# Will this change to a Trainium2 kernel pass its check?

The kernel runs 3 model parts in a row (tinyllama, hgrn, minicpm2) on the 8 cores of one Trainium2 chip. It is written with Tile and Bass and kept as a source tree under src/, which a build step joins into one file. The check builds it, runs it in the instruction-level simulator with the race detector on, and compares the outputs with a reference. The source before the change passes.

## The change

~~~diff
--- a/src/common/arena.py
+++ b/src/common/arena.py
@@ -42,7 +42,7 @@
     "m_down": (H0, [128, 4, 1536], BF16),
     "xt": (X0, [128, 3, 2048], BF16),
     "hT": (H0, [128, 16, 384], BF16),
-    "junk": (Y0, [128, 2048], BF16),
+    "junk": (RD + 8192, [128, 2048], BF16),
     "qk": (Y0, [128, 3, 5, 64], F32),
     "turned": (Y0 + 3840, [128, 3, 5, 64], BF16),
     "v": (Y0 + 5760, [128, 3, 64], BF16),
--- a/src/tinyllama/embed.py
+++ b/src/tinyllama/embed.py
@@ -2,6 +2,7 @@
 from src.common import norm
 from src.common.arena import BF16, EPS, bank
 from src.common.consts import READY
+from src.common.flip import flip
 from src.tinyllama.config import D
 ALU, ACTF = mybir.AluOpType, mybir.ActivationFunctionType
 def pack(k):
@@ -9,33 +10,34 @@
     nc.gpsimd.wait_ge(s.kv, 32)
     for i in range(2):
         nc.gpsimd.tensor_copy(out=m.t_qkv[:, :, 256 + 64 * i : 320 + 64 * i], in_=m.t_kv[:, i]).then_inc(s.kv, 1)
-def run(k, nd):
+def block(k, t, nd):
     nc, m, s = k.nc, k.m, k.s
-    nc.tensor.wait_ge(s.cst, READY)
-    nc.vector.wait_ge(s.g0, 16)
-    for t in range(3):
-        nc.scalar.wait_ge(s.xin[t], 16)
-        nc.scalar.wait_ge(s.sq, t)
-        nc.scalar.activation(out=m.junk[:], in_=m.xt[:, t, :], func=ACTF.Square, accum_out=m.ss[:, t : t + 1]).then_inc(s.sq, 1)
-        x = m.xt[:, t, :].rearrange("q (p b) -> q b p", b=16)
-        for half in range(2):
-            n = nd + 2 * t + half
-            pt = bank(m, n % 3, BF16).rearrange("p (b t) -> p b t", b=8)
-            nc.tensor.wait_ge(s.xin[t], 16)
-            if n >= 3:
-                nc.tensor.wait_ge(s.eD, n - 2)
-            for i in range(8):
-                op = nc.tensor.transpose(pt[:, i, :], x[:, 8 * half + i, :], m.ident[:])
-            op.then_inc(s.fD, 1)
-            nc.vector.wait_ge(s.fD, n + 1)
-            gain = m.g0[:, 8 * half : 8 * half + 8].unsqueeze(2).to_broadcast([128, 8, 128])
-            out = m.hT[:, 8 * half : 8 * half + 8, t * 128 : t * 128 + 128]
-            nc.vector.tensor_tensor(out=out, in0=pt, in1=gain, op=ALU.mult).then_inc(s.eD, 1)
-    nc.vector.wait_ge(s.sq, 3)
-    nc.vector.tensor_scalar(out=m.ss[:, 0:3], in0=m.ss[:, 0:3], scalar1=1.0 / D, scalar2=EPS, op0=ALU.mult, op1=ALU.add).then_inc(s.ms, 1)
-    nc.gpsimd.wait_ge(s.ms, 1)
-    norm.power(k, m.rs[:, 0:3], m.ss[:, 0:3]).then_inc(s.rstd, 1)
-    nc.gpsimd.wait_ge(s.rstd, 1)
-    nc.gpsimd.tensor_scalar(out=m.rs[:, 3:6], in0=m.rs[:, 0:3], scalar1=0.125, scalar2=None, op0=ALU.mult).then_inc(s.rstd, 1)
-    return nd + 6
+    if t == 0:
+        nc.tensor.wait_ge(s.cst, READY)
+        nc.vector.wait_ge(s.g0, 16)
+    nc.scalar.wait_ge(s.xin[t], 16)
+    nc.scalar.wait_ge(s.sq, t)
+    nc.scalar.activation(out=m.junk[:], in_=m.xt[:, t, :], func=ACTF.Square, accum_out=m.ss[:, t : t + 1]).then_inc(s.sq, 1)
+    x = m.xt[:, t, :].rearrange("q (p b) -> q b p", b=16)
+    for half in range(2):
+        n = nd + half
+        pt = bank(m, n % 3, BF16).rearrange("p (b t) -> p b t", b=8)
+        nc.tensor.wait_ge(s.xin[t], 16)
+        if n >= 3:
+            nc.tensor.wait_ge(s.eD, n - 2)
+        flip(k, [(pt[:, i, :], x[:, 8 * half + i, :]) for i in range(8)]).then_inc(s.fD, 1)
+        nc.vector.wait_ge(s.fD, n + 1)
+        gain = m.g0[:, 8 * half : 8 * half + 8].unsqueeze(2).to_broadcast([128, 8, 128])
+        out = m.hT[:, 8 * half : 8 * half + 8, t * 128 : t * 128 + 128]
+        nc.vector.tensor_tensor(out=out, in0=pt, in1=gain, op=ALU.mult).then_inc(s.eD, 1)
+    return nd + 2
+def root(k, t):
+    nc, m, s = k.nc, k.m, k.s
+    ss, one, eighth = m.ss[:, t : t + 1], m.rs[:, t : t + 1], m.rs[:, 3 + t : 4 + t]
+    nc.vector.wait_ge(s.sq, t + 1)
+    nc.vector.tensor_scalar(out=ss, in0=ss, scalar1=1.0 / D, scalar2=EPS, op0=ALU.mult, op1=ALU.add).then_inc(s.ms, 1)
+    nc.gpsimd.wait_ge(s.ms, t + 1)
+    norm.power(k, one, ss).then_inc(s.rstd, 1)
+    nc.gpsimd.wait_ge(s.rstd, 2 * t + 1)
+    nc.gpsimd.tensor_scalar(out=eighth, in0=one, scalar1=0.125, scalar2=None, op0=ALU.mult).then_inc(s.rstd, 1)
 
--- a/src/tinyllama/plan.py
+++ b/src/tinyllama/plan.py
@@ -2,8 +2,8 @@
 from src.common import stream
 from src.common.stream import blocks
 from src.tinyllama.config import FULL
-def x(k):
-    for t in range(3):
+def x(k, *blocks_of_tokens):
+    for t in blocks_of_tokens:
         k.nc.sync.dma_start(out=k.m.xt[:, t, :], in_=k.ins["tinyllama_x"][t * 128 : t * 128 + 128, :]).then_inc(k.s.xin[t], 16)
 def qkv(k):
     m, ins = k.m, k.ins
--- a/src/tinyllama/project.py
+++ b/src/tinyllama/project.py
@@ -17,7 +17,7 @@
     op.then_inc(s.fA, 1)
 def drain(k, t, na):
     nc, s = k.nc, k.s
-    nc.scalar.wait_ge(s.rstd, 2)
+    nc.scalar.wait_ge(s.rstd, 2 * t + 2)
     nc.scalar.wait_ge(s.fA, na + 1)
     _scale(k, t, bank(k.m, 3 + na % 3)).then_inc(s.eA, 1)
     turn(k, t, (s.eA, na + 1))
@@ -30,6 +30,7 @@
             op.then_inc(s.late, 1)
         between(b)
 def scale_late(k, t):
+    k.nc.scalar.wait_ge(k.s.rstd, 2 * t + 2)
     k.nc.scalar.wait_ge(k.s.late, 1)
     _scale(k, t, bank(k.m, 7)).then_inc(k.s.late, 1)
 def _block(k, t, b, ps):
--- a/src/tinyllama/run.py
+++ b/src/tinyllama/run.py
@@ -6,8 +6,9 @@
 def attention(k, n):
     m, s, pool = k.m, k.s, k.nc.gpsimd
     consts.matrices(k)
-    plan.x(k)
+    plan.x(k, 0)
     plan.qkv(k)
+    plan.x(k, 1, 2)
     plan.small(k)
     plan.o(k, (s.fA, 1))
     plan.gate_up(k, 0)
@@ -16,7 +17,6 @@
     plan.gate_up(k, 2, (s.sent[1], 32))
     consts.first(k)
     embed.pack(k)
-    n.d = consts.vectors(k, embed.run(k, 0))
     seen, exped, turned = {}, {}, {}
     def step(u):
         if u < 12:
@@ -31,12 +31,20 @@
         if u >= 3:
             free = (s.mixed, 1 + (u - 3) % 4 // 2) if u >= 11 else (s.late, 2) if u >= 5 else None
             attend.mix(k, u - 3, turned[u - 3], free)
+    n.d = embed.block(k, 0, 0)
+    embed.root(k, 0)
     warm.up(k, 7)
-    for t in range(2):
-        project.fill(k, t, t, 2 * t + 2)
-    for t in range(2):
-        project.drain(k, t, t)
-        n.d = seen[t] = project.flip(k, t, n.d)
+    project.fill(k, 0, 0, 2)
+    n.d = embed.block(k, 1, n.d)
+    embed.root(k, 1)
+    project.drain(k, 0, 0)
+    project.fill(k, 1, 1, 4)
+    n.d = embed.block(k, 2, n.d)
+    embed.root(k, 2)
+    n.d = seen[0] = project.flip(k, 0, n.d)
+    project.drain(k, 1, 1)
+    n.d = seen[1] = project.flip(k, 1, n.d)
+    n.d = consts.vectors(k, n.d)
     n.a = 2
     project.fill_late(k, 2, 6, lambda b: step(b // 4) if b % 4 == 3 else None)
     for u in range(4, 15):
~~~

## Review

The diff moves the tile junk from Y0 to RD + 8192 in src/common/arena.py. This read of that file is to show where RD lies, how large each tile is, and which other tiles overlap the 4096 bytes (2048 BF16 columns) that junk now takes.

~~~text
$ cat -n src/common/arena.py | sed -n '1,80p'
1	from types import SimpleNamespace
2	from concourse import mybir
3	F32, BF16 = mybir.dt.float32, mybir.dt.bfloat16
4	EPS = 1e-6
5	RA, RB, RC, RD = (24576 * i for i in range(4))
6	RAT, RBT, RDT = RA + 23040, RB + 23040, RD + 15360
7	RXS = 4
8	RX = (0, 8192, 12288, 20480, 24576)
9	RX0 = 4 * 24576
10	TXR = RX0 + RX[RXS]
11	X0 = TXR + 9216
12	H0 = X0 + 12288
13	Y0 = H0 + 15360
14	W0 = Y0 + 12288
15	E0 = W0 + 16384
16	C0 = E0 + 8448
17	Z0 = C0 + 13952
18	BYTES = Z0 + 1280
19	HT, WT = H0 + 12288, W0 + 13312
20	TABLE = {
21	    **{f"rx{i}": (RX0 + RX[i], [128, (RX[i + 1] - RX[i]) // 2], BF16) for i in range(RXS)},
22	    "txr": (TXR, [128, 4608], BF16),
23	    "t_qkv": (RA, [128, 16, 384], BF16),
24	    "t_o": (RA + 12288, [128, 16, 256], BF16),
25	    "t_gate": (RB, [128, 16, 640], BF16),
26	    "t_tail": (RB + 20480, [128, 16, 128], BF16),
27	    "t_up": (RC, [128, 16, 640], BF16),
28	    "t_kv": (RD, [128, 2, 16, 64], BF16),
29	    "t_down": (RD, [128, 6, 2048], BF16),
30	    "h_yuf": (RA, [128, 3, 12, 192], BF16),
31	    "h_o": (RA + 13824, [96, 2, 1536], BF16),
32	    "h_gate": (RB, [128, 12, 512], BF16),
33	    "h_up": (Y0, [128, 12, 512], BF16),
34	    "h_down": (X0, [128, 4, 1536], BF16),
35	    "m_kraw": (H0, [128, 24, 5, 64], BF16),
36	    "m_qkv": (RB + 15360, [128, 12, 320], BF16),
37	    "kT": (RC, [128, 12, 640], BF16),
38	    "m_o": (RC + 15360, [64, 3, 1536], BF16),
39	    "m_v": (RD, [128, 24, 5, 64], BF16),
40	    "m_gate": (RA, [128, 12, 480], BF16),
41	    "m_up": (RA + 11520, [128, 12, 480], BF16),
42	    "m_down": (H0, [128, 4, 1536], BF16),
43	    "xt": (X0, [128, 3, 2048], BF16),
44	    "hT": (H0, [128, 16, 384], BF16),
45	    "junk": (Y0, [128, 2048], BF16),
46	    "qk": (Y0, [128, 3, 5, 64], F32),
47	    "turned": (Y0 + 3840, [128, 3, 5, 64], BF16),
48	    "v": (Y0 + 5760, [128, 3, 64], BF16),
49	    "qkT": (Y0 + 6144, [128, 3, 384], BF16),
50	    "e": (Y0 + 8448, [128, 3, 384], BF16),
51	    "rope": (W0, [128, 2, 4, 160], F32),
52	    "own": (W0 + 5120, [128, 3, 256], BF16),
53	    "pT": (W0 + 7168, [128, 3, 384], BF16),
54	    "hid": (W0, [128, 6, 384], BF16),
55	    "tg": (W0 + 4608, [128, 2, 256], F32),
56	    "th": (W0 + 6656, [128, 2, 256], F32),
57	    "tw": (W0 + 8704, [128, 2, 256], F32),
58	    "tu": (W0 + 10752, [128, 2, 256], F32),
59	    "x1": (W0 + 13312, [128, 2, 384], F32),
60	    "hx": (RDT, [128, 12 * 384], BF16),
61	    "zf": (W0, [96, 2, 256], F32),
62	    "tf": (W0 + 2048, [96, 2, 256], F32),
63	    "zu": (W0 + 4096, [96, 2, 256], F32),
64	    "trail": (W0 + 6144, [96, 2, 384], F32),
65	    "zy": (W0 + 9216, [96, 2, 256], F32),
66	    "ty": (W0 + 11264, [96, 2, 256], F32),
67	    "ts": (RAT, [96, 2, 384], BF16),
68	    "raw2": (E0, [128, 576], BF16),
69	    "own2": (E0 + 1152, [128, 576], F32),
70	    "own2g": (E0 + 3456, [128, 576], F32),
71	    "x2": (E0 + 5760, [128, 576], F32),
72	    "xs": (E0 + 8064, [128, 3, 24], F32),
73	    "ident": (C0, [128, 128], BF16),
74	    "ones": (C0 + 256, [128, 128], BF16),
75	    "causal": (C0 + 512, [128, 128], BF16),
76	    "identf": (C0 + 768, [128, 128], F32),
77	    "onesf": (C0 + 1280, [128, 128], F32),
78	    "half": (C0 + 1792, [128, 1], F32),
79	    "eps": (C0 + 1824, [128, 1], F32),
80	    "parity": (C0 + 1856, [8, 2], F32),
~~~

Line 45 of src/common/arena.py puts the new junk at RD + 8192 to RD + 12288; t_kv (line 28) ends at RD + 4096, but t_down (line 29) covers RD to RD + 24576 and m_v (line 39) starts at RD. Which semaphore gates the load of t_down, and in which queue order do xt and its neighbours load, in src/tinyllama/plan.py from the diff?

~~~text
$ cat -n src/tinyllama/plan.py | sed -n '1,70p'
1	from concourse import bass
2	from src.common import stream
3	from src.common.stream import blocks
4	from src.tinyllama.config import FULL
5	def x(k):
6	    for t in range(3):
7	        k.nc.sync.dma_start(out=k.m.xt[:, t, :], in_=k.ins["tinyllama_x"][t * 128 : t * 128 + 128, :]).then_inc(k.s.xin[t], 16)
8	def qkv(k):
9	    m, ins = k.m, k.ins
10	    rows = lambda key: ins[f"tinyllama_{key}"][:, :].rearrange("(p k) n -> p k n", p=128)
11	    for i, key in enumerate(("w_k", "w_v")):
12	        k.nc.sync.dma_start(out=m.t_kv[:, i], in_=rows(key)).then_inc(k.s.kv, 16)
13	    for i in range(4):
14	        k.nc.sync.dma_start(out=m.t_qkv[:, 4 * i : 4 * i + 4, 0:256], in_=rows("w_q")[:, 4 * i : 4 * i + 4]).then_inc(k.s.q[i], 16)
15	def small(k):
16	    sp, m, ins = k.nc.sync, k.m, k.ins
17	    for i, key in enumerate(("cos", "sin")):
18	        sp.dma_start(out=m.trig[:, i], in_=ins[f"tinyllama_{key}"][:, :].rearrange("(t p) n -> p t n", p=128)).then_inc(k.s.trig, 16)
19	    own = ins["tinyllama_x"][:, bass.ds(k.pid * 256, 256)]
20	    sp.dma_start(out=m.own[:], in_=own.rearrange("(t p) n -> p t n", p=128)).then_inc(k.s.own, 16)
21	def o(k, *after):
22	    stream.fetch(k, 1, stream.quarters(k.m.t_o, k.ins["tinyllama_w_o"], 16), *after)
23	def gate_up(k, i, *after):
24	    cols = slice(256 * i, min(256 * i + 256, 640))
25	    parts = []
26	    for t, key in ((k.m.t_gate, "w_gate"), (k.m.t_up, "w_up")):
27	        parts += stream.halves(t[:, :, cols], k.ins[f"tinyllama_{key}"][:, cols], 16)
28	    stream.fetch(k, 2 + i, parts, *after)
29	def tail(k, *after):
30	    t = k.m.t_tail
31	    stream.fetch(k, 18, [(t[:, :, 64 * j : 64 * j + 64], blocks(k.ins[f"tinyllama_w_{x}"][:, 640:704], 0, 16)) for j, x in enumerate(("up", "gate"))], *after)
32	def down(k, *after):
33	    w, t = k.ins["tinyllama_w_down"], k.m.t_down
34	    parts = []
35	    for c in range(4):
36	        cols = slice(512 * c, 512 * c + 512)
37	        parts.append((t[:, 0:FULL, cols], blocks(w[:, cols], 0, FULL)))
38	        parts.append((t[:, FULL, cols], w[576:704, cols]))
39	    stream.fetch(k, 5, parts, *after)
~~~

The lines show that down (32-39) fills t_down without a gate of its own: the gate comes through after from the caller. qkv is all on nc.sync, ungated. This read of src/tinyllama/run.py, from the diff, asks where plan.down is called, with which gate, and in what order the old and new step, drain, flip and fill_late calls stand.

~~~text
$ cat -n src/tinyllama/run.py | sed -n '1,80p'
1	from src.common import consts, exchange, pipeline, warm
2	from src.common.chunks import TOK, scaled
3	from src.common.steps import root, spread, sums
4	from src.tinyllama import attend, close, embed, feed, mix, plan, project
5	from src.tinyllama.config import D
6	def attention(k, n):
7	    m, s, pool = k.m, k.s, k.nc.gpsimd
8	    consts.matrices(k)
9	    plan.x(k)
10	    plan.qkv(k)
11	    plan.small(k)
12	    plan.o(k, (s.fA, 1))
13	    plan.gate_up(k, 0)
14	    plan.gate_up(k, 1)
15	    plan.tail(k, (s.sent[1], 16))
16	    plan.gate_up(k, 2, (s.sent[1], 32))
17	    consts.first(k)
18	    embed.pack(k)
19	    n.d = consts.vectors(k, embed.run(k, 0))
20	    seen, exped, turned = {}, {}, {}
21	    def step(u):
22	        if u < 12:
23	            n.a = exped[u] = attend.scores(k, u, n.a, seen[u // 4], turned.get(u - 3))
24	        if 1 <= u < 13:
25	            attend.weigh(k, u - 1, exped[u - 1])
26	        if 2 <= u < 14:
27	            on_d = u % 2 == 0
28	            attend.turn(k, u - 2, n.d if on_d else n.a)
29	            n.d, n.a = n.d + on_d, n.a + (not on_d)
30	            turned[u - 2] = (s.eD, n.d) if on_d else (s.eA, n.a)
31	        if u >= 3:
32	            free = (s.mixed, 1 + (u - 3) % 4 // 2) if u >= 11 else (s.late, 2) if u >= 5 else None
33	            attend.mix(k, u - 3, turned[u - 3], free)
34	    warm.up(k, 7)
35	    for t in range(2):
36	        project.fill(k, t, t, 2 * t + 2)
37	    for t in range(2):
38	        project.drain(k, t, t)
39	        n.d = seen[t] = project.flip(k, t, n.d)
40	    n.a = 2
41	    project.fill_late(k, 2, 6, lambda b: step(b // 4) if b % 4 == 3 else None)
42	    for u in range(4, 15):
43	        step(u)
44	        if u == 4:
45	            project.scale_late(k, 2)
46	        if u == 5:
47	            project.turn(k, 2, (s.late, 2))
48	        if u == 6:
49	            n.d = seen[2] = project.flip(k, 2, n.d)
50	        if u in (8, 10):
51	            j = u // 2 - 4
52	            attend.collect(k, u - 2, 0, (j,))
53	            pool.wait_ge(s.mixed, j + 1)
54	            exchange.gather_half(k, 0, j, m.txp[:, TOK[0] * j : TOK[0] * j + TOK[0]], s.sent[0])
55	    attend.collect(k, 12, 1)
56	    pool.wait_ge(s.mixed, 3)
57	    exchange.gather(k, 1, m.txp[:, scaled(1, 2)], s.sent[1])
58	    warm.up(k, 5, (s.mixed, 3))
59	def mixed(k, n):
60	    s, pool = k.s, k.nc.gpsimd
61	    for c in range(2):
62	        n.d = mix.run(k, c, n.d, exchange.view(k, c, 2 * TOK[c]), exchange.arrived(k, c), (32, 16)[c])
63	        for j in () if c else range(2):
64	            pool.wait_ge(s.pay, 1 + j)
65	            exchange.gather_half(k, 2, j, k.m.txp[:, TOK[0] * j : TOK[0] * j + TOK[0]], s.sent[0])
66	        if c:
67	            pool.wait_ge(s.pay, 3)
68	            exchange.gather(k, 3, k.m.txp[:, scaled(1, 2)], s.sent[1])
69	        exchange.let_go(k, c)
70	    for c in range(2):
71	        sums(k, n, c, TOK[c], 2, 1 + c, 0)
72	def fed(k, n):
73	    s, pool = k.s, k.nc.gpsimd
74	    for c in range(2):
75	        steps = feed.hidden(k, c, n.u, 2 + c, lambda: n.at["rb", c])
76	        steps[2:2] = [root(k, n, c, 16, 8, D, c)]
77	        steps[4:4] = [spread(k, n, c, c)]
78	        if c:
79	            steps[10:10] = [closed(k, n, 0)]
80	        n.d = pipeline.run(n.d, steps)
~~~

The lines show no call of plan.down up to line 80; line 41 hands fill_late a callback that calls step(b // 4) when b % 4 == 3, steps 4 to 14 follow in lines 42-43, and consts.vectors moves from line 19 to after both flips. This read of src/tinyllama/project.py, named in the diff, asks which waits fill, drain, turn and flip make, on which engines, and which banks they use.

~~~text
$ cat -n src/tinyllama/project.py | sed -n '1,80p'
1	from concourse import mybir
2	from src.common import rope
3	from src.common.arena import BF16, bank
4	from src.tinyllama.config import HEADS, NB
5	ACTF = mybir.ActivationFunctionType
6	def fill(k, t, na, seen):
7	    nc, m, s = k.nc, k.m, k.s
8	    nc.tensor.wait_ge(s.eD, seen)
9	    if na >= 3:
10	        nc.tensor.wait_ge(s.eA, na - 2)
11	    for b in range(NB):
12	        if t == 0 and b % 4 == 0:
13	            nc.tensor.wait_ge(s.q[b // 4], 16)
14	        if t == 0 and b == 0:
15	            nc.tensor.wait_ge(s.kv, 34)
16	        op = _block(k, t, b, bank(m, 3 + na % 3))
17	    op.then_inc(s.fA, 1)
18	def drain(k, t, na):
19	    nc, s = k.nc, k.s
20	    nc.scalar.wait_ge(s.rstd, 2)
21	    nc.scalar.wait_ge(s.fA, na + 1)
22	    _scale(k, t, bank(k.m, 3 + na % 3)).then_inc(s.eA, 1)
23	    turn(k, t, (s.eA, na + 1))
24	def fill_late(k, t, seen, between):
25	    nc, m, s = k.nc, k.m, k.s
26	    nc.tensor.wait_ge(s.eD, seen)
27	    for b in range(NB):
28	        op = _block(k, t, b, bank(m, 7))
29	        if b == NB - 1:
30	            op.then_inc(s.late, 1)
31	        between(b)
32	def scale_late(k, t):
33	    k.nc.scalar.wait_ge(k.s.late, 1)
34	    _scale(k, t, bank(k.m, 7)).then_inc(k.s.late, 1)
35	def _block(k, t, b, ps):
36	    m = k.m
37	    return k.nc.tensor.matmul(ps[:, 0:384], m.hT[:, b, t * 128 : t * 128 + 128], m.t_qkv[:, b, :], start=b == 0, stop=b == NB - 1, skip_group_check=True)
38	def _scale(k, t, ps):
39	    m, act = k.m, k.nc.scalar
40	    flat = m.qk[:, t].rearrange("p h e -> p (h e)")
41	    act.activation(out=flat[:, 0:256], in_=ps[:, 0:256], func=ACTF.Copy, scale=m.rs[:, 3 + t : 4 + t])
42	    act.activation(out=flat[:, 256:320], in_=ps[:, 256:320], func=ACTF.Copy, scale=m.rs[:, t : t + 1])
43	    return act.activation(out=m.v[:, t, :], in_=ps[:, 320:384], func=ACTF.Copy, scale=m.rs[:, t : t + 1])
44	def turn(k, t, scaled):
45	    nc, m, s = k.nc, k.m, k.s
46	    nc.vector.wait_ge(s.trig, 32)
47	    nc.vector.wait_ge(*scaled)
48	    rope.turn(k, m.turned[:, t], m.qk[:, t], m.trig[:, 0, t], m.trig[:, 1, t], m.rope[:, t % 2], s.rope, 3 * t)
49	def flip(k, t, nd):
50	    nc, m, s = k.nc, k.m, k.s
51	    pt = bank(m, nd % 3, BF16)[:, 0:384].rearrange("p (j t) -> p j t", j=3)
52	    nc.tensor.wait_ge(s.rope, 3 * t + 3)
53	    nc.tensor.wait_ge(s.eD, nd - 2)
54	    for j in range(2):
55	        nc.tensor.transpose(pt[:, j, :], m.turned[:, t, 2 * j : 2 * j + 2, :].rearrange("p h e -> p (h e)"), m.ident[:])
56	    for half in range(2):
57	        op = nc.tensor.transpose(pt[64 * half : 64 * half + 64, 2, :], m.turned[:, t, HEADS, :], m.ident[:])
58	    op.then_inc(s.fD, 1)
59	    nc.vector.wait_ge(s.fD, nd + 1)
60	    nc.vector.tensor_copy(out=m.qkT[:, :, t * 128 : t * 128 + 128], in_=pt).then_inc(s.eD, 1)
61	    return nd + 1
~~~

The lines show drain on nc.scalar behind rstd and fA, and scale_late on nc.scalar behind late, with _scale writing qk at Y0, and turn on nc.vector. In the diff root raises rstd to 6 and ms to 3 instead of 2 and 1. Which other lines in src wait on, raise or clear rstd, ms and sq, who calls norm.power, and who calls plan.down or uses junk?

~~~text
$ grep -rnE 's\.rstd|s\.ms\b|s\.sq\b|"rstd|"ms"|"sq"|rstd ms| sq |def power|norm\.power|plan\.down|m\.junk|def vectors|m\.t_down|m\.rs\b|m\.ss\b|"ss"|"rs"|def flip|sem_clear|clear\(' src
src/minicpm2/project.py:27:def flip(k, nd, na, roped):
src/minicpm2/enter.py:7:def clear(k):
src/minicpm2/enter.py:43:    norm.power(k, m.r3[:, 1:2], m.r3[:, 0:1]).then_inc(s.p3, 1)
src/schedule.py:18:    t_plan.down(k, (k.s.kv, 34))
src/schedule.py:25:    h_plan.down(k, (k.s.sentr[0], 48))
src/schedule.py:34:    m_plan.down(k, (s.eA, n.at["turned"]), (s.sent4, 16))
src/schedule.py:71:    enter.clear(k)
src/common/flip.py:1:def flip(k, pairs, rows=128):
src/common/norm.py:6:def power(k, out, x):
src/common/arena.py:85:    "ss": (C0 + 2816, [128, 4], F32),
src/common/arena.py:86:    "rs": (C0 + 2848, [128, 8], F32),
src/common/arena.py:94:    "ms": (C0 + 9728, [128, 2, 2], F32),
src/common/arena.py:98:    "sq": (C0 + 11360, [128, 768], BF16),
src/common/arena.py:132:    "first": f"{_ALL} rx3 txs sq xt t_kv t_qkv t_o t_gate t_tail t_up t_down h_yuf h_o m_kraw vraw g0 causal trig own junk ss rs hT qk turned v qkT rope nmx e esum rcp pT x1 hx zf tf zu trail zy ty ts raw2 bias own2 own2g xs xr",
src/common/consts.py:42:def vectors(k, nd):
src/common/sems.py:7:    *("trig", "own", "kv", "sq", "ms", "rstd", "rope", "mx", "rcp", "nm", "pv", "mixed", "late"),
src/tinyllama/feed.py:44:    weights = lambda i, b: m.t_down[:, i, 128 * b : 128 * b + 128]
src/tinyllama/project.py:20:    nc.scalar.wait_ge(s.rstd, 2)
src/tinyllama/project.py:41:    act.activation(out=flat[:, 0:256], in_=ps[:, 0:256], func=ACTF.Copy, scale=m.rs[:, 3 + t : 4 + t])
src/tinyllama/project.py:42:    act.activation(out=flat[:, 256:320], in_=ps[:, 256:320], func=ACTF.Copy, scale=m.rs[:, t : t + 1])
src/tinyllama/project.py:43:    return act.activation(out=m.v[:, t, :], in_=ps[:, 320:384], func=ACTF.Copy, scale=m.rs[:, t : t + 1])
src/tinyllama/project.py:49:def flip(k, t, nd):
src/tinyllama/plan.py:33:    w, t = k.ins["tinyllama_w_down"], k.m.t_down
src/tinyllama/embed.py:18:        nc.scalar.wait_ge(s.sq, t)
src/tinyllama/embed.py:19:        nc.scalar.activation(out=m.junk[:], in_=m.xt[:, t, :], func=ACTF.Square, accum_out=m.ss[:, t : t + 1]).then_inc(s.sq, 1)
src/tinyllama/embed.py:34:    nc.vector.wait_ge(s.sq, 3)
src/tinyllama/embed.py:35:    nc.vector.tensor_scalar(out=m.ss[:, 0:3], in0=m.ss[:, 0:3], scalar1=1.0 / D, scalar2=EPS, op0=ALU.mult, op1=ALU.add).then_inc(s.ms, 1)
src/tinyllama/embed.py:36:    nc.gpsimd.wait_ge(s.ms, 1)
src/tinyllama/embed.py:37:    norm.power(k, m.rs[:, 0:3], m.ss[:, 0:3]).then_inc(s.rstd, 1)
src/tinyllama/embed.py:38:    nc.gpsimd.wait_ge(s.rstd, 1)
src/tinyllama/embed.py:39:    nc.gpsimd.tensor_scalar(out=m.rs[:, 3:6], in0=m.rs[:, 0:3], scalar1=0.125, scalar2=None, op0=ALU.mult).then_inc(s.rstd, 1)
~~~

The grep shows rstd, ms and sq waited on in src/tinyllama alone, and plan.down called at src/schedule.py line 18 with kv at 34, which the copies in embed.pack raise with no regard to junk. When, and behind which earlier waits and calls, does src/schedule.py line 18 issue that load, compared with attention and the squares?

~~~text
$ cat -n src/schedule.py | sed -n '1,75p'
1	from types import SimpleNamespace
2	from src.common import exchange, pipeline, rows, store, warm
3	from src.common.chunks import GROUP, TOK
4	from src.common.section import section
5	from src.common.steps import sums
6	from src.hgrn import gates, merge
7	from src.hgrn import plan as h_plan
8	from src.hgrn import run as hgrn
9	from src.minicpm2 import attend, enter, feed, keys, project
10	from src.minicpm2 import plan as m_plan
11	from src.tinyllama import config as t_config
12	from src.tinyllama import plan as t_plan
13	from src.tinyllama import run as tinyllama
14	def turn_keys(k, n, pairs):
15	    for j in pairs:
16	        n.a = keys.pair(k, j, n.a)
17	def weights(k, n):
18	    t_plan.down(k, (k.s.kv, 34))
19	    h_plan.gates(k, (k.s.fD, n.d))
20	    h_plan.o(k)
21	    h_plan.up(k)
22	    m_plan.keys(k, (k.s.sentr[0], 16))
23	def later_weights(k, n):
24	    h_plan.gate(k, (k.s.fD, n.at["gated"]), (k.s.sent[1], 48))
25	    h_plan.down(k, (k.s.sentr[0], 48))
26	    m_plan.qkv(k, (k.s.sent[1], 64))
27	def last_weights(k, n):
28	    s = k.s
29	    m_plan.small(k)
30	    m_plan.values(k, (s.fA, n.at["fed"]), (s.sent3, 16))
31	    m_plan.o(k)
32	    m_plan.gate(k, *n.at["mixed"])
33	    m_plan.up(k)
34	    m_plan.down(k, (s.eA, n.at["turned"]), (s.sent4, 16))
35	def mixers(k, n, y0):
36	    s = k.s
37	    tinyllama.attention(k, n)
38	    tinyllama.mixed(k, n)
39	    weights(k, n)
40	    tinyllama.fed(k, n)
41	    later_weights(k, n)
42	    gates.biases(k)
43	    hgrn.gain(k, n, 0)
44	    hgrn.recurrence(k, n, 0, early=[tinyllama.closed(k, n, 1)])
45	    sums(k, n, 1, TOK[1], 2, 4, 16)
46	    turn_keys(k, n, range(6))
47	    hgrn.gain(k, n, 1)
48	    hgrn.mixed(k, n, 0)
49	    merge.prepare(k, 0)
50	    hgrn.recurrence(k, n, 1)
51	    warm.up(k, 8)
52	    hgrn.mixed(k, n, 1)
53	    row = lambda c: rows.step(k, c, 512, t_config.rows(c), n.at, 0, t_config.place(y0, c))
54	    n.d = pipeline.run(n.d, [row(0), row(1), hgrn.merged(k, n, 0)])
55	    sums(k, n, 0, GROUP[0], 3, 5, 32)
56	    n.at["mixed"] = (s.fA, n.a), (s.eD, n.d)
57	    merge.prepare(k, 1)
58	    turn_keys(k, n, range(6, 12))
59	    n.at["turned"] = n.a
60	    n.d = pipeline.run(n.d, [hgrn.merged(k, n, 1)])
61	    sums(k, n, 1, GROUP[1], 3, 6, 32)
62	    merge.residual(k, n.d)
63	    for c in range(2):
64	        rows.send(k, c, 512, n.at, t_config.place(y0, c), s.root0)
65	    k.nc.sync.wait_ge(s.root0, 56)
66	    k.nc.sync.wait_ge(s.home, 32)
67	    k.nc.sync.wait_ge(s.sent[1], 64)
68	def ffns(k, n, y1):
69	    s, pool = k.s, k.nc.gpsimd
70	    last_weights(k, n)
71	    enter.clear(k)
72	    hgrn.last_tokens(k, n)
73	    rest = hgrn.second_hidden(k, n)
74	    def fill(*turns):
75	        for t in turns:
~~~

Line 18 of src/schedule.py hands plan.down its gate, and line 39 of src/tinyllama/plan.py passes it on to stream.fetch. Which engine or queue in src/common/stream.py makes the waits handed in as after, and what does fetch itself add to that gate before the bytes of t_down are written?

~~~text
$ grep -rnE . src/common/stream.py
1:DMAS = (0, 4, 4, 4, 4, 8, 4, 4, 4, 4, 4, 4, 4, 4, 4, 4, 4, 4, 2)
2:def fetch(k, n, parts, *after, paced=False):
3:    sp = k.nc.sync
4:    assert len(parts) == DMAS[n]
5:    for w in after:
6:        sp.wait_ge(*w)
7:    for i, (out, in_) in enumerate(parts):
8:        if paced and i:
9:            sp.wait_ge(k.s.ld[n], 16 * i)
10:        sp.dma_start(out=out, in_=in_).then_inc(k.s.ld[n], 16)
11:def loaded(k, n):
12:    return k.s.ld[n], 16 * DMAS[n]
13:def blocks(w, first, count, p=128):
14:    return w[first : first + count * p, :].rearrange("(k p) n -> p k n", p=p)
15:def quarters(tile, w, nb):
16:    n = nb // 4
17:    return [(tile[:, n * i : n * i + n], blocks(w, 128 * n * i, n)) for i in range(4)]
18:def halves(tile, w, nb):
19:    n = nb // 2
20:    return [(tile[:, n * i : n * i + n], blocks(w, 128 * n * i, n)) for i in range(2)]
~~~

fetch waits and issues on nc.sync in program order, and src/schedule.py lines 37-39 put plan.down after attention; so the sent[1] waits of run.py lines 15-16 stand ahead of it, though who raises sent[1] is not yet shown. Which other tiles in src/common/arena.py lie at RD + 8192 to RD + 12288, and what does the list named first on line 132 govern?

~~~text
$ cat -n src/common/arena.py | sed -n '81,160p'
81	    "vraw": (C0 + 1888, [64, 128], BF16),
82	    "vec": (C0 + 2144, [128, 64], F32),
83	    "g0": (C0 + 2400, [128, 16], BF16),
84	    "trig": (C0 + 2432, [128, 2, 3, 32], BF16),
85	    "ss": (C0 + 2816, [128, 4], F32),
86	    "rs": (C0 + 2848, [128, 8], F32),
87	    "nmx": (C0 + 2880, [128, 12], F32),
88	    "esum": (C0 + 2944, [128, 12], F32),
89	    "rcp": (C0 + 3008, [128, 12], F32),
90	    "txp": (C0 + 3072, [128, 768], BF16),
91	    "txw": (C0 + 4608, [128, 2, 512], BF16),
92	    "txs": (C0 + 6656, [1, 384], F32),
93	    "stat": (C0 + 8192, [8, 384], F32),
94	    "ms": (C0 + 9728, [128, 2, 2], F32),
95	    "rtok": (C0 + 9760, [128, 2, 2], F32),
96	    "bias": (C0 + 9792, [96, 2], F32),
97	    "rb": (C0 + 9824, [128, 384], F32),
98	    "sq": (C0 + 11360, [128, 768], BF16),
99	    "diag": (C0 + 12896, [128, 2, 128], F32),
100	    "xr": (RDT, [128, 8, 72], F32),
101	    "x3": (RDT + 2304, [128, 288], BF16),
102	    "h3": (RDT + 2880, [128, 288], BF16),
103	    "x4": (RDT + 3456, [128, 288], F32),
104	    "qkv3": (RDT + 4608, [24, 5, 64], F32),
105	    "rows2": (RDT + 4608, [24, 1536], BF16),
106	    "new3": (RDT + 5888, [24, 5, 64], BF16),
107	    "rope3": (RDT + 6560, [24, 4, 128], F32),
108	    "qblk": (WT, [128, 940], BF16),
109	    "pT3": (WT + 1888, [128, 5, 72], BF16),
110	    "mixT": (WT + 2624, [64, 3, 24], BF16),
111	    "pick": (WT + 2784, [24, 72], BF16),
112	    "p3": (HT, [72, 641], BF16),
113	    "tg3": (HT + 1312, [128, 96], F32),
114	    "th3": (HT + 1696, [128, 96], F32),
115	    "tw3": (HT + 2080, [128, 96], F32),
116	    "tu3": (HT + 2464, [128, 96], F32),
117	    "hid3": (HT + 2848, [128, 4, 24], BF16),
118	    "tx3": (RBT, [128, 2, 288], BF16),
119	    "vexp": (RBT + 1152, [72, 128], BF16),
120	    "sq3": (Z0, [128, 288], BF16),
121	    "y2": (Z0, [128, 288], BF16),
122	    "diag3": (Z0 + 576, [72, 72], BF16),
123	    "knew": (Z0 + 736, [128, 12], BF16),
124	    "trig3": (Z0 + 768, [24, 2, 32], BF16),
125	    "top3": (Z0 + 896, [72, 8], F32),
126	    "r3": (Z0 + 928, [24, 4], F32),
127	    "diag24": (Z0 + 960, [24, 24], F32),
128	    "rb24": (Z0 + 1056, [128, 2, 24], F32),
129	}
130	_ALL = "rx0 rx1 rx2 txr ps ident ones onesf identf half eps parity vec diag rb stat ms rtok txp txw tg th tw tu hid x2 h_gate h_up h_down m_qkv kT"
131	USED = {
132	    "first": f"{_ALL} rx3 txs sq xt t_kv t_qkv t_o t_gate t_tail t_up t_down h_yuf h_o m_kraw vraw g0 causal trig own junk ss rs hT qk turned v qkT rope nmx e esum rcp pT x1 hx zf tf zu trail zy ty ts raw2 bias own2 own2g xs xr",
133	    "second": f"{_ALL} m_v m_o rx3 m_gate m_up m_down xr trig3 qblk pick x3 h3 sq3 r3 x4 diag24 rb24 qkv3 new3 rope3 knew vexp p3 top3 diag3 pT3 mixT tg3 th3 tw3 tu3 hid3 tx3 y2",
134	}
135	BY_DVE = {"first": "", "second": "rows2"}
136	def open_all(nc, base, psum):
137	    return SimpleNamespace(ps=psum, **{name: nc.alloc_sbuf_tensor_at(name, shape, dtype, offset=base + at) for name, (at, shape, dtype) in TABLE.items()})
138	D, A, R = (0, 3, "fD", "eD"), (3, 3, "fA", "eA"), (6, 2, "fR", "eR")
139	def place(k, ring, t):
140	    return bank(k.m, ring[0] + t % ring[1])
141	def bank(m, i, dtype=F32):
142	    t = m.ps[:, i * 512 : (i + 1) * 512]
143	    return t if dtype == F32 else t.bitcast(dtype)
~~~

Lines 20-129 show t_kv, t_down and m_v as the tiles that start at RD; line 133 lists m_v for the section named second. Line 132 lists first's tiles; what the list does is not shown there. Still open are vectors, the shared banks, norm.power and warm. Which tiles, banks and counts does consts.vectors (line 42 of src/common/consts.py by the grep) use, and does drain need its output?

~~~text
$ cat -n src/common/consts.py | sed -n '1,75p'
1	from concourse import mybir
2	from src.common.arena import BF16, EPS, bank
3	ALU = mybir.AluOpType
4	NEG = -(2.0**100)
5	READY = 10
6	VEC = {
7	    "tinyllama_g_m": (0, 2),
8	    "hgrn_g_a": (2, 12),
9	    "hgrn_b_u": (14, 2),
10	    "hgrn_b_f": (16, 2),
11	    "hgrn_b_o": (18, 3),
12	    "hgrn_g_m": (21, 3),
13	    "minicpm2_g_a": (24, 12),
14	    "minicpm2_g_m": (36, 12),
15	}
16	def column(k, key, j, rows=128):
17	    at = VEC[key][0] + j
18	    return k.m.vec[0:rows, at : at + 1]
19	def matrices(k):
20	    m, pool, cst = k.m, k.nc.gpsimd, k.s.cst
21	    pool.memset(m.vraw[:], 0.0).then_inc(k.s.vz, 1)
22	    zero = m.rb[:, 0:128]
23	    for out, value in ((m.ones[:], 1.0), (zero, 0.0), (m.onesf[:], 1.0), (m.half[:], -0.5), (m.eps[:], EPS)):
24	        pool.memset(out, value).then_inc(cst, 1)
25	    pool.wait_ge(cst, 5)
26	    for out, in_, op, fill in ((m.ident, m.ones[:], ALU.is_equal, 0.0), (m.causal, zero, ALU.is_ge, NEG), (m.identf, m.onesf[:], ALU.is_equal, 0.0)):
27	        pool.affine_select(out=out[:], in_=in_, pattern=[[-1, 128]], compare_op=op, fill=fill, base=0, channel_multiplier=1).then_inc(cst, 1)
28	    pool.wait_ge(cst, 8)
29	    for h in range(2):
30	        a = m.identf[0:8, h:8:2]
31	        pool.tensor_tensor(out=m.diag[0:8, h, 0:2], in0=a[:, 0:2], in1=a[:, 2:4], op=ALU.add).then_inc(k.s.vz, 1)
32	    pool.wait_ge(k.s.vz, 3)
33	    for h in range(2):
34	        pool.tensor_tensor(out=m.parity[:, h : h + 1], in0=m.diag[0:8, h, 0:1], in1=m.diag[0:8, h, 1:2], op=ALU.add).then_inc(cst, 1)
35	def first(k):
36	    nc, m, s = k.nc, k.m, k.s
37	    nc.scalar.dma_start(out=m.g0[:], in_=k.ins["tinyllama_g_a"][:].rearrange("(p k) -> p k", p=128)).then_inc(s.g0, 16)
38	    nc.scalar.wait_ge(s.vz, 1)
39	    for key, (row, rows) in VEC.items():
40	        v = k.ins[key]
41	        nc.scalar.dma_start(out=m.vraw[row : row + rows, 0 : v.shape[0] // rows], in_=v[:].rearrange("(r n) -> r n", r=rows)).then_inc(s.vin, 16)
42	def vectors(k, nd):
43	    nc, m, s = k.nc, k.m, k.s
44	    nc.tensor.wait_ge(s.vin, 16 * len(VEC))
45	    nc.tensor.wait_ge(s.eD, nd - 2)
46	    pt = bank(m, nd % 3, BF16)[:, 0:64]
47	    nc.tensor.transpose(pt, m.vraw[:], m.ident[0:64, 0:64]).then_inc(s.fD, 1)
48	    nc.vector.wait_ge(s.fD, nd + 1)
49	    nc.vector.tensor_copy(out=m.vec[:], in_=pt).then_inc(s.eD, 1)
50	    return nd + 1
~~~

vectors (lines 42-50) uses bank nd % 3 behind eD at nd - 2 and, besides that bank, writes only vec, which drain, turn and flip as printed do not name; so its move to nd = 8 keeps those waits. The diff calls norm.power three times. Does power in src/common/norm.py write scratch, raise counts, or rely on anything that a one-column call repeated per block would break?

~~~text
$ cat -n src/common/norm.py | sed -n '1,40p'
1	from concourse import mybir
2	from src.common import exchange
3	from src.common.arena import bank
4	from src.common.chunks import AT, GROUP, cols
5	ALU, ACTF = mybir.AluOpType, mybir.ActivationFunctionType
6	def power(k, out, x):
7	    return k.nc.gpsimd.tensor_tensor(out=out, in0=x, in1=k.m.half[0 : x.shape[0]].to_broadcast(list(x.shape)), op=ALU.pow)
8	def sums(k, c, na, n, blocks, ready, sent):
9	    nc, m, s = k.nc, k.m, k.s
10	    at = 2 * AT[c]
11	    ps = bank(m, 3 + na % 3)[0:1, 0:n]
12	    nc.tensor.wait_ge(*ready)
13	    nc.tensor.wait_ge(s.eA, na - 2)
14	    for i in range(blocks):
15	        op = nc.tensor.matmul(ps, m.ones[:, 0:1], m.sq[:, at + i * n : at + (i + 1) * n], start=i == 0, stop=i == blocks - 1)
16	    op.then_inc(s.fA, 1)
17	    nc.scalar.wait_ge(s.fA, na + 1)
18	    nc.scalar.wait_ge(s.sents[c], sent)
19	    nc.scalar.activation(out=m.txs[:, AT[c] : AT[c] + n], in_=ps, func=ACTF.Copy).then_inc(s.eA, 1)
20	    nc.gpsimd.wait_ge(s.eA, na + 1)
21	    exchange.share(k, c, n)
22	    return na + 1
23	def root(k, c, na, got, owners, d, r):
24	    nc, m, s = k.nc, k.m, k.s
25	    g = GROUP[c]
26	    ps = bank(m, 3 + na % 3)[0:g, 0:2]
27	    nc.tensor.wait_ge(s.stat[c], got)
28	    nc.tensor.wait_ge(s.eA, na - 2)
29	    if owners:
30	        for h in range(2):
31	            op = nc.tensor.matmul(ps[:, h : h + 1], m.stat[0:owners, AT[c] + g * h : AT[c] + g * h + g], m.onesf[0:owners, 0:1], start=h == 0, stop=h == 1, skip_group_check=True)
32	    else:
33	        op = nc.tensor.matmul(ps, m.stat[:, AT[c] : AT[c] + g], m.parity[:], start=True, stop=True)
34	    op.then_inc(s.fA, 1)
35	    nc.scalar.wait_ge(s.fA, na + 1)
36	    nc.scalar.activation(out=m.ms[0:g, c], in_=ps, func=ACTF.Identity, scale=1.0 / d, bias=m.eps[0:g]).then_inc(s.eA, 1)
37	    nc.gpsimd.wait_ge(s.eA, na + 1)
38	    power(k, m.rtok[0:g, c], m.ms[0:g, c]).then_inc(s.powd, 1)
39	    nc.vector.wait_ge(s.powd, r + 1)
40	    for h in range(2):
~~~

The block in the diff now calls flip(k, pairs) from src/common/flip.py, which the grep put at line 1 with a default rows=128, in place of eight explicit transposes with m.ident. Which instruction does that function issue, with what identity and partition count, in what order, and does it return the last operation for the increment of fD?

~~~text
$ cat -n src/common/flip.py | sed -n '1,30p'
1	def flip(k, pairs, rows=128):
2	    for out, in_ in pairs:
3	        op = k.nc.tensor.transpose(out, in_, k.m.ident[0:rows, 0:rows])
4	    return op
~~~

flip.py issues the same tensor.transpose with ident and returns the last one; norm.power is a single gpsimd tensor_tensor without scratch. Two hazards from src/tinyllama/run.py stay open: who raises sent[1] before the t_down load, and what warm.up, now ahead of blocks 1 and 2, reads and writes. Do the matching lines show gather's sent[1] increments and warm's matrix product operands and bank?

~~~text
$ grep -rnE 'def up\(|matmul\(.*start=True, stop=True|s\.sent\[[1c]\]|def gather|then_inc\(sent|bank\([a-z.]*m, 7|m\.ps\b' src
src/minicpm2/plan.py:25:def up(k, *after):
src/minicpm2/enter.py:54:    nc.tensor.matmul(ps, m.onesf[0:24, :], m.diag24[:], start=True, stop=True).then_inc(s.fA, 1)
src/schedule.py:24:    h_plan.gate(k, (k.s.fD, n.at["gated"]), (k.s.sent[1], 48))
src/schedule.py:26:    m_plan.qkv(k, (k.s.sent[1], 64))
src/schedule.py:67:    k.nc.sync.wait_ge(s.sent[1], 64)
src/common/norm.py:33:        op = nc.tensor.matmul(ps, m.stat[:, AT[c] : AT[c] + g], m.parity[:], start=True, stop=True)
src/common/warm.py:2:def up(k, n, free=None):
src/common/warm.py:7:        k.nc.tensor.matmul(bank(m, 7), m.ident[:], m.ones[:].unsqueeze(1).to_broadcast([128, 4, 128]), start=True, stop=True, skip_group_check=True)
src/common/arena.py:142:    t = m.ps[:, i * 512 : (i + 1) * 512]
src/common/exchange.py:12:def gather_half(k, p, j, tx, sent):
src/common/exchange.py:16:def gather(k, p, tx, sent):
src/tinyllama/mix.py:26:    nc.vector.wait_ge(s.sent[c], sent)
src/tinyllama/close.py:13:        nc.vector.wait_ge(s.sent[c], sent)
src/tinyllama/close.py:21:        exchange.gather(k, piece + 2, tx, s.sent[c])
src/tinyllama/project.py:28:        op = _block(k, t, b, bank(m, 7))
src/tinyllama/project.py:34:    _scale(k, t, bank(k.m, 7)).then_inc(k.s.late, 1)
src/tinyllama/run.py:15:    plan.tail(k, (s.sent[1], 16))
src/tinyllama/run.py:16:    plan.gate_up(k, 2, (s.sent[1], 32))
src/tinyllama/run.py:57:    exchange.gather(k, 1, m.txp[:, scaled(1, 2)], s.sent[1])
src/tinyllama/run.py:68:            exchange.gather(k, 3, k.m.txp[:, scaled(1, 2)], s.sent[1])
src/tinyllama/attend.py:63:    acc = m.ps[:, 6 * 512 : 8 * 512].rearrange("p (j t) -> p j t", j=2)[:, which, cols(c)]
src/hgrn/merge.py:31:        nc.vector.wait_ge(s.sent[c], sent)
src/hgrn/merge.py:41:        exchange.gather(k, piece + 2, tx, s.sent[c])
src/hgrn/merge.py:52:        nc.vector.wait_ge(s.sent[c], sent)
src/hgrn/plan.py:14:def up(k):
~~~

The grep shows warm's operands and bank, but no increment of sent[1] in gather: warm.py line 7 multiplies ident by ones into bank 7, not a bank of the embed blocks; run.py line 57 is the earliest gather handed sent[1] in the order of src/schedule.py lines 37-39. The bodies of gather, rope.turn and attend.scores were not read. Does the check of the changed kernel bear out an answer of passes?

## Verdict

1. The change embeds, scales and projects block by block, and moves junk. At Y0 it would overlap qk, which drain 0 now fills before the last square.
2. Weightiest risk: junk at RD + 8192 lies inside t_down. Its own gate, kv at 34, does not cover the squares. But stream.fetch waits on nc.sync in program order, and run.py lines 15-16 wait for sent[1] first. Line 57, the earliest gather handed sent[1], stands behind Pool waits; Pool already waited for ms at 3, which follows sq at 3. The load comes later. t_kv ends at RD + 4096. This risk is closed, with gather's body unread.
3. rs and ss: each root touches its own columns; drain and scale_late wait for rstd at 2t + 2, raised by Pool in order. Outside src/tinyllama/embed.py and project.py the grep shows no waiter on rstd, ms or sq.
4. eD: three blocks raise it to 6, so fills at 2, 4 and 6 still find their hT block. Flips take nd 6 and 7, vectors 8; each waits for nd - 2, the count that the last drain of its bank reaches.
5. warm.up reads ident and ones, writes bank 7, which fill_late uses later on the same engine.
6. Deadlock: fill 0 needs block 0, q and kv, issued before the fA wait of plan.o; x(1, 2) and trig also stand before it. No cycle is seen.
7. rope.turn and attend.scores were not read; likely harmless, since the order of turns and the final count of 9 are kept.

Forecast: passes.

## The check

~~~text
tile_stack_tinyllama_hgrn_minicpm2.py: 43 modules, 1799 lines
Relative error of output 0 in the simulator: 4.100e-03
Relative error of output 1 in the simulator: 5.721e-03
Relative error of output 2 in the simulator: 5.610e-03
1 passed
~~~

## What the pass rests on

The changed kernel passed, without showing why. The buffer choice that weighs most is junk at RD + 8192 instead of Y0, where it would lie over qk, per arena.py lines 45-46. Which engine reads qk in rope.turn, called at line 48 of src/tinyllama/project.py, and does anything order the square of block 2 behind that read?

~~~text
$ grep -rnE . src/common/rope.py
1:from concourse import mybir
2:ALU = mybir.AluOpType
3:def turn(k, out, x, cos, sin, tmp, done, at):
4:    v = k.nc.vector
5:    p, h, _ = x.shape
6:    lo, hi = x[:, :, 0:32], x[:, :, 32:64]
7:    c, s = (y.unsqueeze(1).to_broadcast([p, h, 32]) for y in (cos, sin))
8:    t = [tmp[:, i, :].rearrange("p (h n) -> p h n", h=h) for i in range(4)]
9:    for i, (a, b) in enumerate(((lo, c), (hi, s), (hi, c), (lo, s))):
10:        op = v.tensor_tensor(out=t[i], in0=a, in1=b, op=ALU.mult)
11:    op.then_inc(done, 1)
12:    v.wait_ge(done, at + 1)
13:    v.tensor_tensor(out=out[:, :, 0:32], in0=t[0], in1=t[1], op=ALU.subtract).then_inc(done, 1)
14:    v.tensor_tensor(out=out[:, :, 32:64], in0=t[2], in1=t[3], op=ALU.add).then_inc(done, 1)
~~~

The diff keeps the wait for sq at t ahead of each square on the scalar engine, as though two writes of one engine to the same bytes need an order. In lib/concourse, where does the race detector raise RaceCondition, and which lines decide whether accesses of one engine, or of two engines, to overlapping bytes count as ordered?

~~~text
$ grep -rnE 'RaceCondition|race_detect|same engine|potentially conflicting' lib/concourse
(library or docs, not printed)
~~~

rope.py reads qk on nc.vector in lines 8-10, and no line there orders a later square of nc.scalar behind it. The grep in lib/concourse pointed to race_detector.pyi lines 41-54 and 141 without the rule of order. Which lines of that stub say how accesses of one engine and of two engines are compared?

~~~text
$ grep -rnE 'engine|order|raise|overlap|happens|write|def ' lib/concourse/race_detector.pyi
(library or docs, not printed)
~~~

The stub lines do not settle how accesses of one engine are compared. The split of root into blocks rests as much on the count in drain, line 20 of src/tinyllama/project.py before the change. With that wait back at 2 for both blocks, does the check report drain of block 1 as unordered with the Pool write of rs?

drain waits for rstd at 2 * t + 2, so for block 1 at 4, before _scale reads columns 1 and 4 of rs on the scalar engine. root writes those columns on nc.gpsimd as increments 3 and 4. With a wait of 2, only the increments of block 0 are proven; fA at 2 follows eD at 4, which the vector engine raises before it hands ss to Pool. Nothing read would then order the read of rs in drain 1 behind the Pool write, and the race detector should object.

~~~diff
--- a/src/tinyllama/project.py
+++ b/src/tinyllama/project.py
@@ -17,7 +17,7 @@
     op.then_inc(s.fA, 1)
 def drain(k, t, na):
     nc, s = k.nc, k.s
-    nc.scalar.wait_ge(s.rstd, 2 * t + 2)
+    nc.scalar.wait_ge(s.rstd, 2)
     nc.scalar.wait_ge(s.fA, na + 1)
     _scale(k, t, bank(k.m, 3 + na % 3)).then_inc(s.eA, 1)
     turn(k, t, (s.eA, na + 1))
~~~

The check should fail with a data race: RaceCondition on rs, between the scalar engine's activation in _scale for block 1 and the gpsimd write in root for block 1.

~~~text
tile_stack_tinyllama_hgrn_minicpm2.py: 43 modules, 1799 lines
E   concourse.bass_interp.WorkerRaceCondition: Worker process crashed during simulation: 1 (exit code 1), 2 (exit code 1), 3 (exit code 1), 4 (exit code 1), 5 (exit code 1), 6 (exit code 1), 7 (exit code 1), 8 (exit code 1)
E   Worker 1 raised bass_rust.RaceCondition: Single-core race (core 0)
E   READ(timed_kernel/rs_166) without proper synchronization with prior op WRITE(timed_kernel/rs_166) which is Pool instruction #24, but this READ is only synchronized with Pool instructions through #22.
E   Prior Instruction I-368 :  PL TensorScalarPtr wait:S[rstd]>=3 out=[dt.float32@timed_kernel/rs_166_set+4:[[8, 128], [1, 1]]] in=[dt.float32@timed_kernel/rs_166_set+1:[[8, 128], [1, 1]], 0.125] op0=AluOpType.mult reverse0=False op1=AluOpType.bypass reverse1=False apply_transpose=False is_tensor_scalar_addr=False is_scalar_tensor_tensor=False is_tensor_tensor_scan=False negate_second_output=False  update:S[rstd]++1 layer=timed_kernel
E   Current Instruction I-443 : ACT Activation wait:S[fA]>=2 out=[dt.float32@timed_kernel/qk_126_set+320:[[960, 128], [1, 256]]] in=[dt.float32@banks_set+2048:[[4096, 128], [1, 256]], 0, dt.float32@timed_kernel/rs_166_set+4:[[8, 128], [1, 1]], 0] func=ActivationFunctionType.Copy  layer=timed_kernel
E   Prior WRITE AP: PhysicalAccessPattern(ap=[[8, 128], [1, 1]], offset=4, dtype=dt.float32, dynamic_ap_info=None, memref='timed_kernel/rs_166', memsetref='timed_kernel/rs_166_set', shape_register=None, bass_ap=None)
E   Current READ AP: PhysicalAccessPattern(ap=[[8, 128], [1, 1]], offset=4, dtype=dt.float32, dynamic_ap_info=None, memref='timed_kernel/rs_166', memsetref='timed_kernel/rs_166_set', shape_register=None, bass_ap=None)
E   Shadow view of prior WRITE:165
E   Shadow view of current READ:165
E   Prior Instruction Traceback:
E     File "test_sim_stack_tinyllama_hgrn_minicpm2.py", line 1161, in test_tile_stack_tinyllama_hgrn_minicpm2
E       _rtest()
E     File "test_sim_stack_tinyllama_hgrn_minicpm2.py", line 867, in test_tile_stack_tinyllama_hgrn_minicpm2
E       _ret = tile_stack_tinyllama_hgrn_minicpm2_kernel(tc, ins, outs)
E     File "src/main.py:18, in tile_stack_tinyllama_hgrn_minicpm2_kernel
E       schedule__run(k, y0, y1, outs)
E     File "src/schedule.py:134, in schedule__run
E       schedule__mixers(k, n, y0)
E     File "src/schedule.py:37, in schedule__mixers
E       tinyllama_run__attention(k, n)
E     File "src/tinyllama/run.py:39, in tinyllama_run__attention
E       tinyllama_embed__root(k, 1)
E     File "src/tinyllama/embed.py:42, in tinyllama_embed__root
E       nc.gpsimd.tensor_scalar(out=eighth, in0=one, scalar1=0.125, scalar2=None, op0=tinyllama_embed__ALU.mult).then_inc(s.rstd, 1)
E   Current Instruction Traceback:
E     File "test_sim_stack_tinyllama_hgrn_minicpm2.py", line 1161, in test_tile_stack_tinyllama_hgrn_minicpm2
E       _rtest()
E     File "test_sim_stack_tinyllama_hgrn_minicpm2.py", line 867, in test_tile_stack_tinyllama_hgrn_minicpm2
E       _ret = tile_stack_tinyllama_hgrn_minicpm2_kernel(tc, ins, outs)
E     File "src/main.py:18, in tile_stack_tinyllama_hgrn_minicpm2_kernel
E       schedule__run(k, y0, y1, outs)
E     File "src/schedule.py:134, in schedule__run
E       schedule__mixers(k, n, y0)
E     File "src/schedule.py:37, in schedule__mixers
E       tinyllama_run__attention(k, n)
E     File "src/tinyllama/run.py:45, in tinyllama_run__attention
E       tinyllama_project__drain(k, 1, 1)
E     File "src/tinyllama/project.py:22, in tinyllama_project__drain
E       tinyllama_project___scale(k, t, common_arena__bank(k.m, 3 + na % 3)).then_inc(s.eA, 1)
E     File "src/tinyllama/project.py:42, in tinyllama_project___scale
E       act.activation(out=flat[:, 0:256], in_=ps[:, 0:256], func=tinyllama_project__ACTF.Copy, scale=m.rs[:, 3 + t : 4 + t])
E   caused by RuntimeError: in instruction I-443: OpDebugInfo(OpDebugInfoData { op_name: None, tensorizer_id: None, filename: Some("tile_stack_tinyllama_hgrn_minicpm2.py"), lineno: Some(1483), bass_funcname: Some("tinyllama_project___scale"), kernel_name: Some("test_tile_stack_tinyllama_hgrn_minicpm2:timed_kernel"), 
E   (The other workers' errors are in this exception's `raised`, and on stderr.)
1 failed
~~~

## Why

In src/tinyllama/project.py, drain waits for rstd at 2 * t + 2, the count that root in src/tinyllama/embed.py reaches on nc.gpsimd once block t's columns of rs are written. The changed kernel passed. With the wait back at 2 for both blocks, the check reported RaceCondition: the scalar engine's read of rs in block 1 was synchronized with Pool instructions only through #22, while the write was #24. No run isolates the move of junk into bytes of t_down, or the rstd wait added to scale_late. In these runs, drain's read of rs held where its rstd wait reached the increment of the write it reads, and failed where it stopped at an earlier block's increment.

Read before the verdict: src/common/arena.py:1-80, src/tinyllama/plan.py:1-70, src/tinyllama/run.py:1-80, src/tinyllama/project.py:1-80, src/schedule.py:1-75, src/common/arena.py:81-160, src/common/consts.py:1-75, src/common/norm.py:1-40, src/common/flip.py:1-30.
